# Will this change to a Trainium2 kernel pass its check?

The kernel runs 3 model parts in a row (fnetb, mingru, cerebras) on the 8 cores of one Trainium2 chip. It is written with Tile and Bass and kept as a source tree under src/, which a build step joins into one file. The check builds it, runs it in the instruction-level simulator with the race detector on, and compares the outputs with a reference. The source before the change passes.

## The change

~~~diff
--- a/src/cerebras/scores.py
+++ b/src/cerebras/scores.py
@@ -7,8 +7,8 @@
     env.put(spread_q=spread_q)
 def clear_weights(env):
     spread_p = [env.arena.take(f"cerebras.spread_p{head}") for head in range(2)]
-    for tile in spread_p:
-        env.nc.gpsimd.memset(tile[:].bitcast(F32), 0.0)
+    env.nc.scalar.memzero(spread_p[0][:].bitcast(F32))
+    env.nc.vector.memset(spread_p[1][:], 0.0)
     env.put(spread_p=spread_p)
 def spread_query(env):
     q, spread = env.get("q", "spread_q")
--- a/src/common/arena.py
+++ b/src/common/arena.py
@@ -13,8 +13,8 @@
 SIZE = {BF16: 2, F32: 4}
 BANK_BYTES = 2048
 BANKS = {
-    "time": (0, 1), "mix": (2, 3, 4), "width": (5, 6),
-    "columns": (7,), "rows": (0, 1), "heads": (6,), "place": (2,),
+    "time": (0, 1), "mix": (6, 7, 0),
+    "columns": (1,), "rows": (0, 1), "heads": (6,), "place": (2,),
     "turn": (4, 5, 2, 3), "keys": (6, 7, 0, 1),
     "up": (0, 1, 2, 3), "gate": (0, 1), "update": (2, 3),
     "ends": (4, 5),
--- a/src/common/consts.py
+++ b/src/common/consts.py
@@ -61,11 +61,12 @@
         env = self.env
         table = env.nc.inline_tensor(place_table(), name="places")
         number = self.number(env.nc.scalar)
-        self.x_own = env.arena.take("fnetb.x_own")
+        self.x_rows = env.arena.take("fnetb.x_rows")
         self.place_row = env.arena.take("const.place_row", parts=1)
         sem = env.tc.alloc_semaphore("place")
-        with env.tc.tile_critical(done={(sem, 32): [self.place_row[:], self.x_own[:]]}):
-            env.nc.scalar.dma_start(out=self.x_own[:], in_=env.ins["fnetb_x"][bass.ds(number * P, P), :]).then_inc(sem, 16)
+        pair = env.ins["fnetb_x"][bass.ds(number // 2 * (2 * P), 2 * P), :].rearrange("(s p) d -> p s d", s=2)
+        with env.tc.tile_critical(done={(sem, 32): [self.place_row[:], self.x_rows[:]]}):
+            env.nc.scalar.dma_start(out=self.x_rows[:], in_=pair).then_inc(sem, 16)
             env.nc.scalar.dma_start(out=self.place_row[:], in_=table[bass.ds(number, 1), :]).then_inc(sem, 16)
     def spread_place(self):
         nc, arena = self.env.nc, self.env.arena
--- a/src/common/halves.py
+++ b/src/common/halves.py
@@ -1,15 +1,16 @@
 from src.common.env import ALU
 from src.common.pipeline import copied, products, uses
+from src.common.products import add_to
 CHUNK = 384
 WIDTH = 2 * CHUNK
 OWN, OTHER = 0, 1
 COLS = [slice(c * CHUNK, (c + 1) * CHUNK) for c in range(2)]
-def half_sums(env, mine, part, reads, rest=None, rest_reads=(), mark=None):
-    port, theirs = env.exchange.port, env.get("theirs")
+def half_sums(env, mine, part, reads, rest=None, rest_reads=(), mark=None, into="theirs"):
+    port, theirs = env.exchange.port, env.get(into)
     mine = env.arena.take(mine)
     copied(env, "other", CHUNK, [(part(OTHER, cols), mine[:, cols]) for cols in COLS], uses(read=reads(OTHER), written=[mine]))
-    port.go(port.swap("theirs", mine[:]))
-    port.receive("theirs", 16)
+    port.go(port.swap(into, mine[:]))
+    port.receive(into, 16)
     if mark:
         spot = env.arena.small("spot", [1])
         env.marks.set(mark, env.nc.gpsimd.tensor_copy(spot[:], theirs[:, 0:1]))
@@ -25,4 +26,7 @@
 def add_halves(env, own, theirs, out):
     for ps, cols in zip(own, COLS):
         env.nc.vector.tensor_tensor(out[:, cols], ps, theirs[:, cols], ALU.add)
+def complete(env, own, theirs):
+    for ps, cols in zip(own, COLS):
+        add_to(env, ps, env.consts.ident[:], theirs[:, cols])
 
--- a/src/fnetb/config.py
+++ b/src/fnetb/config.py
@@ -4,6 +4,8 @@
 EPS = 1e-6
 BLOCKS = WIDTH // 128
 TIME_BLOCKS = TOKENS // 128
+HALF_WIDTH = WIDTH // 2
+HALF_BLOCKS = HALF_WIDTH // 128
 HALF_HIDDEN = HIDDEN // 2
 HIDDEN_BLOCKS = HALF_HIDDEN // 128
 CHUNK = 384
@@ -11,7 +13,10 @@
     "fnetb_w_m0up": (None, "hbm"),
     "fnetb_b_m0up": ("hbm",),
     "fnetb_w_m0down": ("hbm", None),
-    "fnetb_cos_t": (("core_a", "core_b", "hbm"), None),
-    "fnetb_sin_t": (("core_a", "core_b", "hbm"), None),
+    "fnetb_x": (None, "hbm"),
+    "fnetb_cos_d": ("hbm", None),
+    "fnetb_sin_d": ("hbm", None),
+    "fnetb_cos_t": (("core_a", "core_b"), None),
+    "fnetb_sin_t": (("core_a", "core_b"), None),
 }
 
--- a/src/fnetb/loads.py
+++ b/src/fnetb/loads.py
@@ -2,16 +2,16 @@
 from src.common.vectors import spread_row
 def load_transform(env):
     take, ins, stream = env.arena.take, env.ins, env.stream
-    time, x, width = take("fnetb.time"), env.arena.take_all("fnetb.x"), env.arena.take_all("fnetb.width")
-    stream.load(time, [(time[:, i, :], ins[name][:, :]) for i, name in enumerate(("fnetb_cos_t", "fnetb_sin_t"))])
+    time, x, width = take("fnetb.time"), env.arena.take_all("fnetb.x"), take("fnetb.width")
+    tokens = [ins[name].rearrange("(s p) t -> p s t", s=2) for name in ("fnetb_cos_t", "fnetb_sin_t")]
+    stream.load(time, [(time[:, i], tokens[i]) for i in range(2)])
     rows = ins["fnetb_x"].rearrange("(p k) d -> p k d", p=P)
     for i, tile in enumerate(x):
-        stream.load(tile, [(tile[:], rows[:, 2 * i : 2 * i + 2, :])])
+        stream.load(tile, [(tile[:], rows[:, 4 * i : 4 * i + 4, :])])
     rows = [ins[name].rearrange("(p k) d -> p k d", p=P) for name in ("fnetb_cos_d", "fnetb_sin_d")]
-    for i, tile in enumerate(width):
-        stream.load(tile, [(tile[:, j], rows[j][:, 2 * i : 2 * i + 2, :]) for j in range(2)])
+    stream.load(width, [(width[:, i], rows[i]) for i in range(2)])
     env.consts.number(env.nc.sync)
-    env.put(time=time, x=x, width=width, x_own=env.consts.x_own)
+    env.put(time=time, x=x, width=width)
 def load_up(env):
     env.put(fnetb_w_up=env.stream.rows("fnetb.w_up", "fnetb_w_m0up"))
 def load_down(env):
--- a/src/fnetb/norm_a.py
+++ b/src/fnetb/norm_a.py
@@ -1,19 +1,15 @@
 from src.common.env import P
-from src.common.halves import OTHER, OWN
+from src.common.halves import OWN
 from src.common.norms import center, mean_and_rstd
 from src.common.turns import turn_out
 from src.common.vectors import keep_columns
 from src.fnetb.config import BLOCKS, CHUNK, EPS
 def norm_a(env):
-    x, x1, normed = env.get("mixed_x"), env.arena.take_all("fnetb.x1"), env.arena.take("fnetb.normed")
-    theirs, h = env.arena.take("fnetb.theirs"), env.arena.take("mingru.h")
-    port = env.exchange.begin(x1=x1[OTHER][:], theirs=theirs[:], h=h[:, OTHER, :])
+    x, x1, normed, port = *env.get("mixed_x", "x1"), env.arena.take("fnetb.normed"), env.exchange.port
     moments, rstd = mean_and_rstd(env, x, EPS)
     center(env, [normed[:, c * CHUNK : (c + 1) * CHUNK] for c in range(2)], x, moments, rstd)
-    keep_columns(env)
     outs = [x1[OWN][:, m * P : (m + 1) * P] for m in range(BLOCKS)]
     turn_out(env, normed[:], outs, "fnetb_g_a0", "fnetb_b_a0")
     port.go(port.swap("x1", x1[OWN][:]))
     port.receive("x1", 16)
-    env.put(x1=x1, theirs=theirs, mingru_h=h)
 
--- a/src/fnetb/plan.py
+++ b/src/fnetb/plan.py
@@ -1,12 +1,14 @@
 from src.common.env import BF16, F32
-from src.fnetb.config import BLOCKS, HALF_HIDDEN, HIDDEN_BLOCKS, TIME_BLOCKS, TOKENS, WIDTH
+from src.fnetb.config import BLOCKS, HALF_BLOCKS, HALF_HIDDEN, HALF_WIDTH, HIDDEN_BLOCKS, TIME_BLOCKS, TOKENS, WIDTH
 PLAN = {
-    "x": ("key", 0, [2, WIDTH], BF16, 4),
-    "width": ("key", 12288, [2, 2, WIDTH], BF16, 3),
-    "time": ("key", 30720, [2, TOKENS], BF16),
-    "turned_time": ("key", 34816, [TIME_BLOCKS, 256], BF16),
-    "x_own": ("key", 38912, [WIDTH], BF16),
-    "mixed": ("key", 40448, [BLOCKS, 256], BF16),
+    "time": ("key", 0, [2, 2, TOKENS], BF16),
+    "x": ("key", 8192, [TIME_BLOCKS // 2, HALF_WIDTH], BF16, 2),
+    "width": ("key", 14336, [2, HALF_BLOCKS, WIDTH], BF16),
+    "turned_time": ("key", 23552, [TIME_BLOCKS, 512], BF16),
+    "mixed": ("key", 31744, [HALF_BLOCKS, 2, 2, 128], BF16),
+    "x_rows": ("key", 34816, [2, HALF_WIDTH], BF16),
+    "residual": ("key", 36352, [2, WIDTH], BF16),
+    "theirs_x": ("act", 16896, [WIDTH], BF16),
     "w_up": ("val", 0, [2, HALF_HIDDEN], BF16, BLOCKS // 2),
     "w_down": ("val", 18432, [4, WIDTH], BF16, HIDDEN_BLOCKS // 4),
     "normed": ("act", 0, [WIDTH], BF16),
--- a/src/fnetb/transform.py
+++ b/src/fnetb/transform.py
@@ -1,37 +1,60 @@
+from concourse import bass
 from src.common.env import ACT, P
+from src.common.halves import OTHER, complete, half_sums
 from src.common.products import every
 from src.common.turns import turn_blocks
-from src.fnetb.config import BLOCKS, CHUNK, TIME_BLOCKS
+from src.common.vectors import keep_columns, spread_columns
+from src.fnetb.config import HALF_BLOCKS, HALF_WIDTH, TIME_BLOCKS, WIDTH
+EARLY = TIME_BLOCKS - 2
+def begin(env):
+    x1, h = env.arena.take_all("fnetb.x1"), env.arena.take("mingru.h")
+    theirs_x, theirs = env.arena.take("fnetb.theirs_x"), env.arena.take("fnetb.theirs")
+    env.exchange.begin(theirs_x=theirs_x[:], x1=x1[OTHER][:], theirs=theirs[:], h=h[:, OTHER, :])
+    env.put(x1=x1, theirs_x=theirs_x, theirs=theirs, mingru_h=h)
+def place(parity, half):
+    return 1 - parity if half else parity
 def turn_time(env):
     nc, time = env.nc, env.get("time")
     turned = env.arena.take("fnetb.turned_time")
-    for i in range(2):
-        ps = turn_blocks(env, "time", i, [time[:, i, every(TIME_BLOCKS, k)] for k in range(TIME_BLOCKS)])
-        nc.vector.tensor_copy(turned[:, :, i * P : (i + 1) * P], ps[:])
+    for i in range(4):
+        ps = turn_blocks(env, "time", i, [time[:, i // 2, i % 2, every(TIME_BLOCKS, k)] for k in range(TIME_BLOCKS)])
+        out = turned[:, :, i * P : (i + 1) * P]
+        nc.scalar.activation(out, ps[:], ACT.Copy) if i % 2 else nc.vector.tensor_copy(out, ps[:])
     env.put(turned_time=turned)
 def mix_time(env):
-    nc = env.nc
-    x, turned = env.get("x", "turned_time")
-    sums = [env.arena.bank("mix", j, [2, 256]) for j in range(3)]
-    for k in range(TIME_BLOCKS):
-        for m in range(BLOCKS):
-            nc.tensor.matmul(sums[m // 2][:, m % 2, :], x[k // 2][:, k % 2, every(BLOCKS, m)], turned[:, k, :],
-                             start=k == 0 and m % 2 == 0, stop=k == TIME_BLOCKS - 1 and m % 2 == 1)
+    nc, (x, turned) = env.nc, env.get("x", "turned_time")
+    sums = [env.arena.bank("mix", m, [4, P]) for m in range(HALF_BLOCKS)]
+    order = [(k, m) for k in range(EARLY) for m in range(HALF_BLOCKS)]
+    order += [(k, m) for m in range(HALF_BLOCKS) for k in range(EARLY, TIME_BLOCKS)]
+    for k, m in order:
+        nc.tensor.matmul(sums[m][:].rearrange("p s t -> p (s t)"), x[k // 4][:, k % 4, every(HALF_BLOCKS, m)], turned[:, k, :],
+                         start=k == 0, stop=k == TIME_BLOCKS - 1)
     mixed = env.arena.take("fnetb.mixed")
-    for j in range(3):
-        nc.vector.tensor_copy(mixed[:, 2 * j : 2 * j + 2, :P], sums[j][:, :, :P])
-        nc.scalar.activation(mixed[:, 2 * j : 2 * j + 2, P:], sums[j][:, :, P:], ACT.Copy, scale=-1.0)
+    for m in range(HALF_BLOCKS):
+        for half in range(2):
+            to = bass.ds(place(env.consts.parity(nc.vector), half), 1)
+            nc.vector.tensor_copy(mixed[:, m, 0, to], sums[m][:, half : half + 1, :])
+        for half in range(2):
+            to = bass.ds(place(env.consts.parity(nc.scalar), half), 1)
+            nc.scalar.activation(mixed[:, m, 1, to], sums[m][:, 2 + half : 3 + half, :], ACT.Copy, scale=-1.0)
     env.put(mixed=mixed)
+def place_residual(env):
+    nc, rows = env.nc, env.consts.x_rows
+    residual, parity = env.arena.take("fnetb.residual"), env.consts.parity(nc.vector)
+    nc.vector.memset(residual[:], 0.0)
+    flat = residual[:].rearrange("p s d -> p (s d)")
+    for half in range(2):
+        first = place(parity, half) * WIDTH + parity * HALF_WIDTH
+        nc.vector.tensor_copy(flat[:, bass.ds(first, HALF_WIDTH)], rows[:, half, :])
+    env.put(residual=residual)
 def mix_width(env):
-    x_own, mixed, width = env.get("x_own", "mixed", "width")
-    outs = [env.arena.bank("width", c) for c in range(2)]
-    cols = [slice(c * CHUNK, (c + 1) * CHUNK) for c in range(2)]
-    for m in range(BLOCKS):
-        for i in range(2):
-            for c in range(2):
-                env.nc.tensor.matmul(outs[c][:, :CHUNK], mixed[:, m, i * P : (i + 1) * P], width[m // 2][:, i, m % 2, cols[c]],
-                                     start=m == 0 and i == 0, stop=False)
-    for c in range(2):
-        env.nc.tensor.matmul(outs[c][:, :CHUNK], env.consts.ident[:], x_own[:, cols[c]], start=False, stop=True)
-    env.put(mixed_x=[out[:, :CHUNK] for out in outs])
+    mixed, width, residual, c = *env.get("mixed", "width", "residual"), env.consts
+    def part(slot, cols):
+        pairs = [(mixed[:, m, i, slot, :], width[:, i, m, cols]) for m in range(HALF_BLOCKS) for i in range(2)]
+        return [*pairs, (c.ident[:], residual[:, slot, cols])]
+    own, theirs = half_sums(env, "fnetb.mine", part, lambda slot: [mixed, width, residual, c.ident], into="theirs_x")
+    spread_columns(env)
+    keep_columns(env)
+    complete(env, own, theirs)
+    env.put(mixed_x=own)
 
--- a/src/schedule.py
+++ b/src/schedule.py
@@ -18,12 +18,12 @@
 from src.common.halves import OTHER, OWN
 from src.common.outputs import store_columns, store_tokens
 from src.common.tables import load_table, start_block, warm_up
-from src.common.vectors import spread_columns
 from src.fnetb import loads as fnetb_loads
 from src.fnetb.down import down as fnetb_down
 from src.fnetb.norm_a import norm_a as fnetb_norm_a
 from src.fnetb.norm_b import norm_b
-from src.fnetb.transform import mix_time, mix_width, turn_time
+from src.fnetb.transform import begin as begin_layers
+from src.fnetb.transform import mix_time, mix_width, place_residual, turn_time
 from src.fnetb.up import up as fnetb_up
 from src.mingru import loads as mingru_loads
 from src.mingru.chain import scans, send_ends, start_states
@@ -50,13 +50,15 @@
 def warm(products, turn=0):
     return lambda env: warm_up(env, products, turn)
 STAGES = (
+    ("f.begin", begin_layers),
     ("f.load", fnetb_loads.load_transform),
     ("short", depth(3)),
     ("f.load", fnetb_loads.load_up),
     ("f.load", fnetb_loads.load_down),
     ("m.load", mingru_loads.load_gates),
-    ("warm", warm(36)),
+    ("warm", warm(28)),
     ("f.turn", turn_time),
+    ("f.residual", place_residual),
     ("f.mix_time", mix_time),
     ("f.mix_width", mix_width),
     ("c.load", keys_in(0, 2)),
@@ -64,8 +66,6 @@
     ("c.load", keys_in(2, 4)),
     ("m.load", mingru_loads.load_gate),
     ("c.load", keys_in(4, 7)),
-    ("f.columns", spread_columns),
-    ("warm", warm(16, 1)),
     ("f.norm_a", fnetb_norm_a),
     ("table", table(ACT.Gelu_apprx_tanh)),
     ("f.up", fnetb_up),
@@ -98,28 +98,31 @@
     ("c.keys", keys_turned(8, "aa")),
     ("m.norm_m", lambda env: mingru_norm_m(env, keys_turned(10, "aaa"), warm(30))),
     ("c.load", keys_in(8, 12)),
-    ("c.load", values_in(0, 4)),
+    ("c.load", values_in(0, 5)),
+    ("c.load", values_in(9, 11)),
     ("m.begin", begin_down),
     ("m.gate_up", gate_up),
     ("c.clear", clear_query),
     ("m.down", mingru_down),
     ("c.keys", keys_turned(13, "adadada")),
+    ("c.load", values_in(11, 12)),
     ("c.hand_over", hand_over),
     ("c.keys", keys_turned(20, "adad")),
     ("c.clear", clear_slots),
     ("warm", warm(12)),
     ("c.norm_a", cerebras_norm_a),
     ("hold", hold("x")),
-    ("c.load", values_in(4, 5)),
-    ("c.load", values_in(9, 12)),
+    ("short", depth(1)),
     ("c.load", cerebras_loads.load_out),
-    ("c.clear", clear_weights),
+    ("c.load", lambda env: cerebras_loads.load_up(env, 0)),
+    ("short", depth(3)),
     ("c.query", start_block),
     ("c.query", query_and_key),
     ("c.query", spread_query),
     ("c.new", new_scores),
     ("c.begin", begin_mix),
     ("table", table(ACT.Exp)),
+    ("c.clear", clear_weights),
     ("c.scores", lambda env: scores(env, 0)),
     ("c.scores", lambda env: scores(env, 1)),
     ("c.softmax", lambda env: exponentials(env, 0)),
@@ -136,12 +139,9 @@
     ("c.bias", cerebras_loads.spread_bias_down),
     ("warm", warm(40)),
     ("c.out", cerebras_out),
-    ("hold", hold("mix")),
-    ("c.load", lambda env: cerebras_loads.load_up(env, 0, 3)),
     ("warm", warm(74)),
     ("c.norm_m", cerebras_norm_m),
     ("hold", hold("x2")),
-    ("c.load", lambda env: cerebras_loads.load_up(env, 3)),
     ("c.load", cerebras_loads.load_down),
     ("c.begin", begin_parts),
     ("c.up", cerebras_up),
~~~

## Review

The diff moves loads in the schedule: values_in(4, 5) and values_in(9, 12) go earlier, load_up(env, 0) loses its range and now precedes the query, clear_weights goes after the Exp table, and a depth(1) and a second depth(3) are new. Which stages stand around these loads, and what do depth, hold and values_in do in src/schedule.py?

~~~text
$ cat -n src/schedule.py | sed -n '34,113p'
34	from src.mingru.norm_m import norm_m as mingru_norm_m
35	from src.mingru.out_proj import begin as begin_out
36	from src.mingru.out_proj import out_proj
37	from src.mingru.recurrence import finish_scans, side_branch, weigh_scans
38	def keys_in(first, last):
39	    return lambda env: load_keys(env, range(first, last))
40	def keys_turned(first, engines):
41	    return lambda env: turn_keys(env, range(first, first + len(engines)), engines)
42	def values_in(first, last):
43	    return lambda env: load_values(env, range(first, last))
44	def hold(mark):
45	    return lambda env: env.stream.hold(mark)
46	def depth(loads):
47	    return lambda env: env.stream.shorten(loads)
48	def table(function):
49	    return lambda env: load_table(env, function)
50	def warm(products, turn=0):
51	    return lambda env: warm_up(env, products, turn)
52	STAGES = (
53	    ("f.load", fnetb_loads.load_transform),
54	    ("short", depth(3)),
55	    ("f.load", fnetb_loads.load_up),
56	    ("f.load", fnetb_loads.load_down),
57	    ("m.load", mingru_loads.load_gates),
58	    ("warm", warm(36)),
59	    ("f.turn", turn_time),
60	    ("f.mix_time", mix_time),
61	    ("f.mix_width", mix_width),
62	    ("c.load", keys_in(0, 2)),
63	    ("m.load", mingru_loads.load_side_and_out),
64	    ("c.load", keys_in(2, 4)),
65	    ("m.load", mingru_loads.load_gate),
66	    ("c.load", keys_in(4, 7)),
67	    ("f.columns", spread_columns),
68	    ("warm", warm(16, 1)),
69	    ("f.norm_a", fnetb_norm_a),
70	    ("table", table(ACT.Gelu_apprx_tanh)),
71	    ("f.up", fnetb_up),
72	    ("f.down", fnetb_down),
73	    ("f.rows", fnetb_loads.spread_rows),
74	    ("m.place", lambda env: env.consts.spread_place()),
75	    ("table", table(ACT.Silu)),
76	    ("c.keys", keys_turned(0, "aa")),
77	    ("m.load", mingru_loads.load_up_and_down),
78	    ("c.load", values_in(5, 9)),
79	    ("f.norm_b", norm_b),
80	    ("m.place", lambda env: env.consts.keep_place()),
81	    ("m.norm_a", lambda env: mingru_norm_a(env, keys_turned(2, "aa"))),
82	    ("m.scans", lambda env: scans(env, OWN)),
83	    ("m.begin", begin_out),
84	    ("m.scans", lambda env: scans(env, OTHER)),
85	    ("m.side", lambda env: side_branch(env, 0, 2)),
86	    ("m.ends", send_ends),
87	    ("m.side", lambda env: side_branch(env, 2, 6)),
88	    ("m.weigh", weigh_scans),
89	    ("c.bias", cerebras_loads.pick_biases),
90	    ("c.keys", keys_turned(4, "aaaa")),
91	    ("m.start", start_states),
92	    ("c.load", keys_in(7, 8)),
93	    ("c.load", cerebras_loads.load_q),
94	    ("c.load", cerebras_loads.load_kv),
95	    ("m.finish", finish_scans),
96	    ("m.out", out_proj),
97	    ("hold", hold("m.theirs")),
98	    ("c.keys", keys_turned(8, "aa")),
99	    ("m.norm_m", lambda env: mingru_norm_m(env, keys_turned(10, "aaa"), warm(30))),
100	    ("c.load", keys_in(8, 12)),
101	    ("c.load", values_in(0, 4)),
102	    ("m.begin", begin_down),
103	    ("m.gate_up", gate_up),
104	    ("c.clear", clear_query),
105	    ("m.down", mingru_down),
106	    ("c.keys", keys_turned(13, "adadada")),
107	    ("c.hand_over", hand_over),
108	    ("c.keys", keys_turned(20, "adad")),
109	    ("c.clear", clear_slots),
110	    ("warm", warm(12)),
111	    ("c.norm_a", cerebras_norm_a),
112	    ("hold", hold("x")),
113	    ("c.load", values_in(4, 5)),
~~~

Lines 44-47 show that hold passes a mark to stream.hold and depth calls stream.shorten; values_in(0, 4), line 101, comes after hold("m.theirs") at line 97. From env.stream.hold and env.stream.shorten in lines 45 and 47: how does src/common/stream.py order loads, which queue carries them, and what makes a load wait?

~~~text
$ cat -n src/common/stream.py | sed -n '1,70p'
1	from src.common.env import P
2	from src.common.ordering import wait_for
3	FIRST_DEPTH, DEPTH = 8, 3
4	RUN = 2048
5	class Stream:
6	    def __init__(self, env):
7	        self.env = env
8	        self.ring = [env.tc.alloc_semaphore(f"stream_{i}") for i in range(FIRST_DEPTH)]
9	        self.turn = 0
10	        self.depth, self.run = FIRST_DEPTH, None
11	        self.holder = None
12	    def shorten(self, depth=DEPTH):
13	        self.depth, self.run = depth, RUN
14	    def hold(self, mark):
15	        self.holder = self.env.marks[mark]
16	    def load(self, tile, pieces):
17	        tc, sem = self.env.tc, self.ring[self.turn % self.depth]
18	        self.turn += 1
19	        with tc.tile_critical(done={(sem, 16 * len(pieces)): [tile[:]]}):
20	            section = tc.active_crit_inst
21	            for out, in_ in pieces:
22	                self.env.nc.sync.dma_start(out=out, in_=in_, max_dma_last_dim=self.run).then_inc(sem, 16)
23	        if self.holder is not None:
24	            wait_for(self.env, section, self.holder, "the stream is held")
25	            self.holder = None
26	    def rows(self, name, source, first=0, last=None):
27	        weight = name if isinstance(name, Weight) else Weight(self.env, name)
28	        rows = self.env.ins[source].rearrange("(p k) n -> p k n", p=P)
29	        for i in range(first, len(weight.tiles) if last is None else last):
30	            at = i * weight.per
31	            self.load(weight.tiles[i], [(weight.tiles[i][:], rows[:, at : at + weight.per, :])])
32	        return weight
33	class Weight:
34	    def __init__(self, env, name):
35	        self.tiles = env.arena.take_all(name)
36	        self.per = self.tiles[0].shape[1]
37	    def __getitem__(self, k):
38	        return self.tiles[k // self.per][:, k % self.per, :]
~~~

Stream lines 16-25 show that loads go out on nc.sync inside tile_critical, that the semaphore is ring[turn % depth], and that only the first load after hold gets the extra wait. Lines 114 on of src/schedule.py were not shown; the diff has load_up there after hold("x"). Names such as cerebras.spread_p0 come through env.arena: which bytes do the planned tiles get in src/cerebras/plan.py?

~~~text
$ cat -n src/cerebras/plan.py | sed -n '1,60p'
1	from src.cerebras.config import BLOCKS, COLS, CORE_HIDDEN, HALF_WIDTH, HIDDEN_BLOCKS, WIDTH
2	from src.common.env import BF16, F32
3	STATS = 12
4	PLAN = {
5	    "keys_full": ("key", 0, [128, 128], BF16),
6	    "keys_shared": ("key", 32768, [64, 128], BF16),
7	    "raw_key": ("key", 32768, [16, 128], BF16, 4),
8	    "raw_val": ("val", 36864, [16, 128], BF16, 3),
9	    "raw_wa": ("wa", 18432, [16, 128], BF16, 4),
10	    "values": ("val", 0, [2, 8, 128], BF16, 12),
11	    "w_q": ("wa", 0, [BLOCKS, 256], BF16),
12	    "w_k": ("wa", 6144, [BLOCKS, 256], BF16),
13	    "w_v": ("wa", 12288, [BLOCKS, 256], BF16),
14	    "w_up": ("wb", 12288, [2, CORE_HIDDEN], BF16, BLOCKS // 2),
15	    "w_down": ("wa", 0, [2, WIDTH], BF16, HIDDEN_BLOCKS // 2),
16	    "spread_q": ("wb", 0, [6144], BF16),
17	    "spread_p0": ("wa", 18432, [4096], BF16),
18	    "spread_p1": ("wa", 26624, [2048], BF16),
19	    "w_o": ("wb", 30720, [BLOCKS, COLS], BF16),
20	    "head_bias": ("const", 6144, [2, 2], F32),
21	    "head_rows": ("const", 6176, [2, 128], BF16),
22	    "x": ("act", 0, [COLS], BF16),
23	    "columns": ("act", 12288, [HALF_WIDTH // 128, 128], BF16),
24	    "own_columns": ("act", 21504, [HALF_WIDTH // 128, 128], BF16),
25	    "normed": ("act", 23040, [HALF_WIDTH], BF16),
26	    "q": ("act", 3072, [2, 128], BF16),
27	    "k": ("act", 3584, [2, 128], BF16),
28	    "v": ("act", 4096, [2, 128], F32),
29	    "scratch": ("act", 5120, [128], F32),
30	    "h": ("act", 6144, [2, BLOCKS, 128], BF16),
31	    "weights": ("act", 22912, [8, 16, 8], BF16, 2),
32	    "mix": ("act", 14336, [2, 128], BF16),
33	    "mix_turned": ("act", 14848, [COLS], BF16),
34	    "all_mix": ("act", 15360, [8, COLS], BF16),
35	    "x2": ("act", 18432, [COLS], F32),
36	    "x2_short": ("act", 19200, [COLS + STATS], BF16),
37	    "all_x2": ("act", 19616, [8, COLS + STATS], BF16),
38	    "normed_m": ("act", 22912, [WIDTH], BF16),
39	    "h_m": ("act", 6144, [BLOCKS, 128], BF16),
40	    "hidden": ("act", 9216, [HIDDEN_BLOCKS, 128], BF16),
41	    "parts": ("act", 10752, [8, COLS], BF16),
42	    "partial": ("act", 26112, [WIDTH], BF16),
43	    "y": ("act", 3456, [COLS], BF16),
44	    "box": ("act", 19584, [8, COLS], BF16),
45	    "bias_down": ("const", 6720, [COLS], F32),
46	}
~~~

The diff's fnetb plan puts tiles in the key, act and val regions; the overlap question needs each region's tiles in every plan. Which other plan lines place a tile in one of these regions, and at which offsets?

~~~text
$ grep -rnE '"(key|act|val|[a-z]+)", [0-9]+, \[|^[A-Z_]+ = |REGION' src
src/main.py:15:PLANS = {"const": CONST_PLAN, "fnetb": FNETB_PLAN, "mingru": MINGRU_PLAN, "cerebras": CEREBRAS_PLAN}
src/schedule.py:52:STAGES = (
src/common/halves.py:3:CHUNK = 384
src/common/halves.py:4:WIDTH = 2 * CHUNK
src/common/halves.py:6:COLS = [slice(c * CHUNK, (c + 1) * CHUNK) for c in range(2)]
src/common/arena.py:4:ZONES = {
src/common/arena.py:13:SIZE = {BF16: 2, F32: 4}
src/common/arena.py:14:BANK_BYTES = 2048
src/common/arena.py:15:BANKS = {
src/common/stream.py:4:RUN = 2048
src/common/tables.py:1:BLOCK = 256
src/common/consts.py:6:NOT_BEFORE = 8
src/common/consts.py:7:PLAN = {
src/common/consts.py:8:    "ident": ("const", 0, [P], BF16),
src/common/consts.py:9:    "ident32": ("const", 256, [P], F32),
src/common/consts.py:10:    "ones": ("const", 768, [P], BF16),
src/common/consts.py:11:    "columns": ("const", 1024, [COLUMNS], F32),
src/common/consts.py:12:    "rows": ("const", 1536, [sum(n for _, n in ROWS)], BF16),
src/common/consts.py:13:    "place_row": ("const", 7488, [NOT_BEFORE], F32),
src/common/consts.py:14:    "minus_half": ("const", 7520, [1], F32),
src/common/consts.py:15:    "place_short": ("const", 7552, [NOT_BEFORE], BF16),
src/common/consts.py:16:    "place": ("const", 7584, [NOT_BEFORE], F32),
src/common/consts.py:17:    "own_column": ("const", 7616, [8], BF16),
src/common/consts.py:18:    "narrow": ("act", 6144, [6 * P], BF16),
src/common/consts.py:19:    "wide": ("act", 7680, [12 * P], BF16),
src/common/consts.py:20:    "by_block": ("wb", 16384, [12 * P], BF16),
src/common/consts.py:21:    "heads": ("act", 29440, [P], BF16),
src/common/consts.py:22:    "zeros": ("zero", 0, [192], BF16),
src/common/consts.py:23:    "early_rows": ("wb", 30208, [sum(n for _, n in EARLY_ROWS)], BF16),
src/common/consts.py:74:        self.place_sums = arena.bank("place", 0, [NOT_BEFORE])
src/common/vectors.py:4:PACKS = {
src/common/vectors.py:9:COLUMNS = sum(blocks * pitch for blocks, pitch, _ in PACKS.values())
src/common/vectors.py:10:ROWS = (
src/common/vectors.py:13:HEADS = ("cerebras_b_q", "cerebras_b_k")
src/common/vectors.py:14:EARLY_ROWS = (("fnetb_g_b0", 768), ("fnetb_b_b0", 768))
src/common/vectors.py:38:    v.sums = env.arena.bank("columns", 0, [COLUMNS], BF16)
src/common/vectors.py:65:    turned = env.arena.bank("heads", 0, [2, 3], dtype=BF16)
src/common/turns.py:3:SHARE = {6: "dadada", 12: "dadadaddadad"}
src/common/env.py:5:ALU = mybir.AluOpType
src/common/env.py:6:ACT = mybir.ActivationFunctionType
(189 lines in all)
~~~

The grep gave only consts offsets and not the full placement list, so that question stays open. src/cerebras/plan.py lines 8 to 10, 17 and 18 put raw_val over values 9 to 11 and spread_p over raw_wa. How does src/common/arena.py, changed by the diff, turn overlapping plan bytes and banks into waits?

~~~text
$ cat -n src/common/arena.py | sed -n '1,80p'
1	from math import prod
2	from concourse import bass
3	from src.common.env import BF16, F32, P
4	ZONES = {
5	    "const": (0, 8192),
6	    "key": (8192, 49152),
7	    "val": (57344, 49152),
8	    "wa": (106496, 36864),
9	    "wb": (143360, 36864),
10	    "act": (180224, 30720),
11	    "zero": (210944, 384),
12	}
13	SIZE = {BF16: 2, F32: 4}
14	BANK_BYTES = 2048
15	BANKS = {
16	    "time": (0, 1), "mix": (2, 3, 4), "width": (5, 6),
17	    "columns": (7,), "rows": (0, 1), "heads": (6,), "place": (2,),
18	    "turn": (4, 5, 2, 3), "keys": (6, 7, 0, 1),
19	    "up": (0, 1, 2, 3), "gate": (0, 1), "update": (2, 3),
20	    "ends": (4, 5),
21	    "other": (2, 3), "own": (4, 5),
22	    "query": (0, 1), "key": (4, 5), "new": (6, 7), "scores": (2, 3), "value": (0, 1), "weights": (4, 5),
23	    "attended": (0, 1), "mixed": (6, 7), "out": (0,), "down": (4, 5, 6), "sum": (0,), "bias": (7,), "warm": (7, 1),
24	}
25	class Arena:
26	    def __init__(self, tc, stack, plans):
27	        self.sbuf = stack.enter_context(tc.tile_pool(name="arena", bufs=1))
28	        self.psum = stack.enter_context(tc.tile_pool(name="banks", bufs=1, space=bass.MemoryType.PSUM))
29	        self.small_pool = stack.enter_context(tc.tile_pool(name="small", bufs=2))
30	        self.plan = {f"{layer}.{name}": spec for layer, plan in plans.items() for name, spec in plan.items()}
31	        for name, (zone, at, shape, dtype, *copies) in self.plan.items():
32	            need = prod(shape) * SIZE[dtype] * (copies[0] if copies else 1)
33	            assert at % 32 == 0 and at + need <= ZONES[zone][1], f"{name} does not fit in zone {zone}: {at} + {need}"
34	        self.serial = 0
35	    def label(self, name):
36	        self.serial += 1
37	        return f"{name.replace('.', '_')}_{self.serial}"
38	    def take(self, name, copy=0, parts=P):
39	        zone, at, shape, dtype, *copies = self.plan[name]
40	        assert copy < (copies[0] if copies else 1)
41	        offset = ZONES[zone][0] + at + copy * prod(shape) * SIZE[dtype]
42	        label = self.label(name)
43	        return self.sbuf.tile([parts, *shape], dtype, name=label, tag=label, offset=offset)
44	    def take_all(self, name):
45	        return [self.take(name, i) for i in range(self.plan[name][4])]
46	    def bank(self, purpose, turn=0, shape=(512,), dtype=F32, parts=P):
47	        assert prod(shape) * SIZE[dtype] <= BANK_BYTES
48	        label = self.label(f"ps_{purpose}")
49	        bank = BANKS[purpose][turn % len(BANKS[purpose])]
50	        return self.psum.tile([parts, *shape], dtype, name=label, tag=label, offset=bank * BANK_BYTES)
51	    def small(self, tag, shape, dtype=F32, parts=P):
52	        return self.small_pool.tile([parts, *shape], dtype, name=tag, tag=tag)
~~~

src/common/arena.py lines 38-50 give planned tiles and banks a fixed offset, and nothing there waits; ordering is left to the tile pools. Hazards: mingru.h, now taken at the first stage, if it meets consts.narrow and wide (act 6144, 7680); theirs_x bytes shared; values 9 to 11 over raw_val; load_up over wb tiles still live; spread_p clearing; banks. Which mingru tiles share these bytes in src/mingru/plan.py?

~~~text
$ cat -n src/mingru/plan.py | sed -n '1,60p'
1	from src.common.env import BF16, F32
2	from src.mingru.config import BLOCKS, HALF_HIDDEN, HALF_INNER, HIDDEN_BLOCKS, INNER_BLOCKS, WIDTH
3	SCAN = [INNER_BLOCKS, 2, 128]
4	PLAN = {
5	    "w_f": ("wa", 0, [3, HALF_INNER], BF16, BLOCKS // 3),
6	    "w_u": ("wa", 9216, [3, HALF_INNER], BF16, BLOCKS // 3),
7	    "w_y": ("wa", 18432, [3, HALF_INNER], BF16, BLOCKS // 3),
8	    "w_o": ("wa", 27648, [3, WIDTH], BF16, INNER_BLOCKS // 3),
9	    "w_gate": ("wb", 0, [3, HALF_HIDDEN], BF16, BLOCKS // 3),
10	    "w_up": ("wb", 12288, [3, HALF_HIDDEN], BF16, BLOCKS // 3),
11	    "w_down": ("wb", 24576, [4, WIDTH], BF16, HIDDEN_BLOCKS // 4),
12	    "keep": ("val", 0, SCAN, F32),
13	    "runs": ("val", 6144, [2, *SCAN], F32),
14	    "rest": ("val", 18432, [128], F32, 2),
15	    "side": ("val", 0, [2, 128], BF16, INNER_BLOCKS),
16	    "trail": ("val", 3072, [INNER_BLOCKS, 128], BF16, 2),
17	    "ends": ("const", 7648, [2, INNER_BLOCKS, 2], F32),
18	    "factors": ("const", 7744, [INNER_BLOCKS, 8], F32),
19	    "fold": ("const", 7936, [INNER_BLOCKS, 8], F32),
20	    "start": ("const", 8128, [2, INNER_BLOCKS], F32),
21	    "all_ends": ("act", 3072, [4, 128], F32),
22	    "ends_rows": ("act", 5120, [128], F32),
23	    "normed": ("act", 0, [WIDTH], BF16),
24	    "h": ("act", 21504, [2, WIDTH], BF16),
25	    "mine": ("act", 12288, [WIDTH], BF16),
26	    "theirs": ("act", 15360, [WIDTH], BF16),
27	    "sum": ("act", 18432, [WIDTH], F32),
28	    "normed_m": ("act", 1536, [WIDTH], BF16),
29	    "h_m": ("act", 24576, [WIDTH], BF16, 2),
30	    "hidden": ("act", 6144, [HIDDEN_BLOCKS, 128], BF16, 2),
31	    "mine_m": ("act", 13824, [WIDTH], BF16),
32	    "theirs_m": ("act", 16896, [WIDTH], BF16),
33	    "y": ("act", 29184, [WIDTH], BF16),
34	}
~~~

src/mingru/plan.py line 24 puts mingru.h at act 21504, away from act 6144 and 7680; theirs_m, line 32, takes the bytes of theirs_x. Values 9 and 10 over raw_val[0] and raw_val[1] remain: from load_keys, turn_keys and raw_val, which keys lie in raw_val, and who takes w_up?

~~~text
$ grep -rnE 'raw_|def load_keys|def turn_keys|def load_values|take_all\("cerebras|spread_p|\.marks|load_up|memzero|fnetb\.(theirs|x1|mine|h|sum)|"(x1|theirs|mine|h|hidden|normed[_a-z]*|sum[_a-z]*|own[_a-z]*)": \("act", [0-9]+, \[(WIDTH|BLOCKS|HALF_WIDTH|HIDDEN_BLOCKS)' src
src/schedule.py:55:    ("f.load", fnetb_loads.load_up),
src/schedule.py:74:    ("m.place", lambda env: env.consts.spread_place()),
src/schedule.py:77:    ("m.load", mingru_loads.load_up_and_down),
src/schedule.py:140:    ("c.load", lambda env: cerebras_loads.load_up(env, 0, 3)),
src/schedule.py:144:    ("c.load", lambda env: cerebras_loads.load_up(env, 3)),
src/common/halves.py:15:        env.marks.set(mark, env.nc.gpsimd.tensor_copy(spot[:], theirs[:, 0:1]))
src/common/stream.py:15:        self.holder = self.env.marks[mark]
src/common/consts.py:70:    def spread_place(self):
src/common/env.py:14:        self.marks = Marks()
src/fnetb/down.py:14:    env.put(fnetb_sums=half_sums(env, "fnetb.mine", part, lambda slot: [hidden[slot], *w_down.tiles], rest,
src/fnetb/norm_a.py:8:    x, x1, normed = env.get("mixed_x"), env.arena.take_all("fnetb.x1"), env.arena.take("fnetb.normed")
src/fnetb/norm_a.py:9:    theirs, h = env.arena.take("fnetb.theirs"), env.arena.take("mingru.h")
src/fnetb/plan.py:12:    "normed": ("act", 0, [WIDTH], BF16),
src/fnetb/plan.py:13:    "x1": ("act", 3072, [WIDTH], BF16, 2),
src/fnetb/plan.py:14:    "hidden": ("act", 6144, [HIDDEN_BLOCKS, 128], BF16, 2),
src/fnetb/plan.py:15:    "mine": ("act", 12288, [WIDTH], BF16),
src/fnetb/plan.py:16:    "theirs": ("act", 15360, [WIDTH], BF16),
src/fnetb/plan.py:17:    "sum": ("act", 18432, [WIDTH], F32),
src/fnetb/up.py:7:    c, (x1, w_up), hidden = env.consts, env.get("x1", "fnetb_w_up"), env.arena.take_all("fnetb.hidden")
src/fnetb/loads.py:15:def load_up(env):
src/fnetb/norm_b.py:8:    total, y = env.arena.take("fnetb.sum"), env.arena.take("fnetb.y")
src/mingru/plan.py:23:    "normed": ("act", 0, [WIDTH], BF16),
src/mingru/plan.py:25:    "mine": ("act", 12288, [WIDTH], BF16),
src/mingru/plan.py:26:    "theirs": ("act", 15360, [WIDTH], BF16),
src/mingru/plan.py:27:    "sum": ("act", 18432, [WIDTH], F32),
src/mingru/plan.py:28:    "normed_m": ("act", 1536, [WIDTH], BF16),
src/mingru/plan.py:30:    "hidden": ("act", 6144, [HIDDEN_BLOCKS, 128], BF16, 2),
src/mingru/loads.py:10:def load_up_and_down(env):
src/cerebras/norm_m.py:9:    env.marks.set("x2", nc.vector.bn_aggr(moments[:], all_x2[:, :, COLS:].bitcast(F32)))
src/cerebras/mix.py:12:    values, spread = env.get("values"), env.get("spread_p")[head]
src/cerebras/norm_a.py:18:            env.marks.set("x", done)
src/cerebras/plan.py:7:    "raw_key": ("key", 32768, [16, 128], BF16, 4),
src/cerebras/plan.py:8:    "raw_val": ("val", 36864, [16, 128], BF16, 3),
src/cerebras/plan.py:9:    "raw_wa": ("wa", 18432, [16, 128], BF16, 4),
src/cerebras/plan.py:17:    "spread_p0": ("wa", 18432, [4096], BF16),
src/cerebras/plan.py:18:    "spread_p1": ("wa", 26624, [2048], BF16),
src/cerebras/plan.py:24:    "own_columns": ("act", 21504, [HALF_WIDTH // 128, 128], BF16),
src/cerebras/plan.py:25:    "normed": ("act", 23040, [HALF_WIDTH], BF16),
src/cerebras/plan.py:38:    "normed_m": ("act", 22912, [WIDTH], BF16),
src/cerebras/plan.py:40:    "hidden": ("act", 9216, [HIDDEN_BLOCKS, 128], BF16),
(54 lines in all)
~~~

The cut list gave no cerebras loader, so the raw_val question stays open; it showed fnetb.x1 at act 3072 and fnetb.theirs at 15360, so theirs_x 16896 to 18432 meets none of them. From cerebras_loads in src/schedule.py: how does load_up behave with first 0 and no last?

~~~text
$ cat -n src/cerebras/loads.py | sed -n '1,70p'
1	from concourse import bass
2	from src.common.env import P
3	from src.common.vectors import spread_row, turn_heads
4	def load_projection(env, name):
5	    tile = env.arena.take(f"cerebras.{name}")
6	    rows = env.ins[f"cerebras_{name}"].rearrange("(k p) n -> p k n", p=P)
7	    full = bass.ds(env.consts.parity(env.nc.sync) * (2 * P), P)
8	    env.stream.load(tile, [(tile[:, :, :P], rows[:, :, full]), (tile[:, :, P:], rows[:, :, P : 2 * P])])
9	    env.put(**{f"cerebras_{name}": tile})
10	def load_q(env):
11	    load_projection(env, "w_q")
12	def load_kv(env):
13	    load_projection(env, "w_k")
14	    load_projection(env, "w_v")
15	def load_out(env):
16	    tile = env.arena.take("cerebras.w_o")
17	    env.stream.load(tile, [(tile[:], env.ins["cerebras_w_o"].rearrange("(h p) n -> p h n", p=P))])
18	    env.put(cerebras_w_o=tile)
19	def load_up(env, first, last=None):
20	    weight = env.get("cerebras_w_up") if first else "cerebras.w_up"
21	    env.put(cerebras_w_up=env.stream.rows(weight, "cerebras_w_up", first, last))
22	def load_down(env):
23	    env.put(cerebras_w_down=env.stream.rows("cerebras.w_down", "cerebras_w_down"))
24	def pick_biases(env):
25	    nc, consts = env.nc, env.consts
26	    parity = consts.parity(nc.vector)
27	    bias, rows = env.arena.take("cerebras.head_bias"), env.arena.take("cerebras.head_rows", parts=1)
28	    heads = turn_heads(env)
29	    nc.vector.tensor_copy(bias[:, :, 0:1], heads[:, :, bass.ds(parity * 2, 1)])
30	    nc.vector.tensor_copy(bias[:, :, 1:2], heads[:, :, 1:2])
31	    three = consts.row("cerebras_b_v")
32	    nc.vector.tensor_copy(rows[:, 0, :], three[:, bass.ds(parity * (2 * P), P)])
33	    nc.vector.tensor_copy(rows[:, 1, :], three[:, P : 2 * P])
34	    env.put(head_bias=bias, head_rows=rows)
35	def spread_bias_down(env):
36	    tile = env.arena.take("cerebras.bias_down")
37	    spread_row(env, "cerebras_b_down", tile, "bias")
38	    env.put(bias_down=tile)
~~~

src/cerebras/loads.py lines 19-21 and src/common/stream.py lines 26-36 show that first 0 takes the whole cerebras.w_up set and that no last loads each of its tiles; raw key and value loads are not in these lines. From load_keys, load_values and turn_keys in src/schedule.py: which file defines them, and which raw tile holds which key?

~~~text
$ grep -rnE . src/cerebras/keys.py
grep: src/cerebras/keys.py: No such file or directory
~~~

The file src/cerebras/keys.py does not exist, so the raw-tile question is not answered. From load_keys, load_values and turn_keys in src/schedule.py lines 38-43: in which file and on which lines under src/cerebras are raw tiles and values taken, indexed and loaded?

~~~text
$ grep -rnE 'raw_(key|val|wa)"|raw|RAW|def (load_keys|turn_keys|load_values|hand_over|clear_slots)|stream\.load|take\(.*values|take\(.*keys|values\[|"values"' src/cerebras
src/cerebras/mix.py:12:    values, spread = env.get("values"), env.get("spread_p")[head]
src/cerebras/mix.py:22:                              values[chunk][:, place, j, :], octet == 0 and j == 0, octet == per_group - 1 and j == 7))
src/cerebras/mix.py:23:    products(env, steps, uses(read=[spread, *(values[i] for i in sorted(used))], written=[ps]))
src/cerebras/norm_a.py:4:def clear_slots(env):
src/cerebras/hand_over.py:6:def hand_over(env):
src/cerebras/plan.py:7:    "raw_key": ("key", 32768, [16, 128], BF16, 4),
src/cerebras/plan.py:8:    "raw_val": ("val", 36864, [16, 128], BF16, 3),
src/cerebras/plan.py:9:    "raw_wa": ("wa", 18432, [16, 128], BF16, 4),
src/cerebras/plan.py:10:    "values": ("val", 0, [2, 8, 128], BF16, 12),
src/cerebras/cache.py:7:RAW = [("raw_key", 0), ("raw_key", 1), ("raw_key", 2), ("raw_key", 3), ("raw_val", 0), ("raw_val", 1), ("raw_val", 2),
src/cerebras/cache.py:8:       ("raw_key", 0), ("raw_wa", 0), ("raw_wa", 1), ("raw_wa", 2), ("raw_wa", 3)]
src/cerebras/cache.py:14:def load_values(env, chunks):
src/cerebras/cache.py:17:        tile = env.arena.take("cerebras.values", chunk)
src/cerebras/cache.py:18:        env.live.setdefault("values", {})[chunk] = tile
src/cerebras/cache.py:23:        env.stream.load(tile, [(tile[:, o].rearrange("p j e -> p (j e)"), rows[o]) for o in range(OCTETS)])
src/cerebras/cache.py:24:def load_keys(env, chunks):
src/cerebras/cache.py:26:        name, slot = RAW[chunk]
src/cerebras/cache.py:28:        env.live.setdefault("raw_keys", {})[chunk] = tile
src/cerebras/cache.py:34:            env.stream.load(tile, [(tile[:, 8 * i : 8 * i + 8].rearrange("p t e -> p (t e)"), keys[first + i]) for i in range(2)])
src/cerebras/cache.py:36:            env.stream.load(tile, [(tile[:], head[:, 16 * chunk : 16 * (chunk + 1), :])])
src/cerebras/cache.py:37:def turn_keys(env, groups, engines):
src/cerebras/cache.py:38:    keys, raw = env.live.setdefault("keys", {}), env.get("raw_keys")
src/cerebras/cache.py:43:            keys[head] = env.arena.take(("cerebras.keys_full", "cerebras.keys_shared")[head])
src/cerebras/cache.py:44:        turned = turn_blocks(env, "keys", group, [raw[chunk][:, 8 * half + t, :] for t in range(8)])
src/cerebras/loads.py:8:    env.stream.load(tile, [(tile[:, :, :P], rows[:, :, full]), (tile[:, :, P:], rows[:, :, P : 2 * P])])
src/cerebras/loads.py:17:    env.stream.load(tile, [(tile[:], env.ins["cerebras_w_o"].rearrange("(h p) n -> p h n", p=P))])
~~~

src/cerebras/cache.py lines 7-8 and 26 put chunks 4, 5, 6 in raw_val 0, 1, 2; groups two per chunk are likely, from half on line 44, and schedule lines 98-99 turn 8 to 12, before the place where the diff loads values 9 and 10. The diff also clears spread_p0 with nc.scalar.memzero: where does lib/concourse define memzero, and does its line show how the scalar engine writes the zeros?

~~~text
$ grep -rnE 'memzero|def memset|memset_zero|fill_zero' lib/concourse
(library or docs, not printed)
~~~

lib/concourse/bass_primitives_rust.pyi lines 458-460 and 749-751 declare memset and memzero, act_sets.py lists a zero-fill in many tables; how scalar fills is not shown. Values 4 is at val 16384 to 20480, over mingru runs and rest of src/mingru/plan.py lines 13-14: where in src are those tiles and the by_block, narrow and wide tiles taken or fetched, and where are parity and begin defined?

~~~text
$ grep -rnE 'mingru\.(runs|rest|keep|w_up|w_down)"|get\(.*"(runs|rest|mingru_w_up|mingru_w_down)"|const\.(by_block|narrow|wide|early_rows)|def (parity|add_to|receive|swap|begin|go|number)\b|(runs|rest) = ' src
src/common/products.py:7:def add_to(env, out, left, right):
src/common/consts.py:54:    def number(self, engine):
src/common/consts.py:58:    def parity(self, engine):
src/common/vectors.py:22:    tiles = [take("const.early_rows", parts=1), take("const.rows", parts=1)]
src/common/exchange.py:17:    def begin(self, **buffers):
src/common/exchange.py:32:    def go(self, *moves):
src/common/exchange.py:43:    def receive(self, dst, total):
src/common/exchange.py:45:    def swap(self, dst, src):
src/mingru/down.py:5:def begin(env):
src/mingru/down.py:10:    hidden, w_down = env.get("hidden", "mingru_w_down")
src/mingru/chain.py:12:    ends, runs, parity = *env.get("ends", "runs"), env.consts.parity(nc.vector)
src/mingru/recurrence.py:18:        env.put(keep=take("mingru.keep"), runs=take("mingru.runs"), half_bias=bias)
src/mingru/recurrence.py:19:    keep, runs, bias = env.get("keep", "runs", "half_bias")
src/mingru/recurrence.py:33:            rest = take("mingru.rest", (c // 2 + slot) % 2)
src/mingru/recurrence.py:52:    side, runs = env.get("side", "runs")
src/mingru/recurrence.py:57:    runs, start = env.get("runs", "start")
src/mingru/out_proj.py:6:def begin(env):
src/mingru/gate_up.py:7:    h, w_gate, w_up = env.get("mingru_h_m", "mingru_w_gate", "mingru_w_up")
src/cerebras/down.py:4:def begin(env):
src/cerebras/mix.py:7:def begin(env):
~~~

The last grep placed keep, runs and rest in src/mingru/recurrence.py and runs also in src/mingru/chain.py; gate_up.py line 7 and down.py line 10 fetch w_gate, w_up and w_down. Parity and begin have definitions; it printed no take line for by_block, narrow or wide. Open are semaphore reuse under depth(1), the exchange handshake, and scalar memzero. Does the changed kernel pass the check?

## Verdict

1. The change splits the first transform between paired cores, begins the exchange earlier, and moves cerebras loads and clears. 2. Before, values 4 and 9 to 11 followed hold("x"). Now values 9 and 10 follow keys_turned(10, "aaa"). cache.py lines 7-8 map chunks 4, 5, 6 to raw_val 0, 1, 2; with two groups per chunk (likely), raw_val 0 and 1 end with group 11 and raw_val 2 with 13, before values 11. 3. Values 4, val 16384 to 20480, lies over runs and rest. The printed takes and fetches are in chain.py and recurrence.py, likely finished by finish_scans at schedule line 95, before line 101. 4. cerebras.w_up starts at wb 12288, over mingru.w_up and w_down; gate_up.py and down.py fetch those, and their stages, lines 103 and 105, precede the load. 5. theirs_x, act 16896 to 18432, lies between fnetb.theirs (ends 16896) and fnetb.sum (starts 18432); mingru.theirs_m reuses it later. 6. stream.py lines 17-25 pick ring[turn % depth]: depth(1) reuses one semaphore for successive loads. That tile_critical orders each reuse is likely but unread, so a semaphore race stays open; it weighs most. 7. Also open: the exchange handshake in begin, scalar memzero, the scheduler's treatment of overlapping tiles, PSUM readers of the changed banks. No read line makes any of them fire, so the likely outcome is that it passes.

Forecast: passes.

## The check

~~~text
tile_stack_fnetb_mingru_cerebras.py: 50 modules, 1685 lines
Relative error of output 0 in the simulator: 3.777e-03
Relative error of output 1 in the simulator: 6.192e-03
Relative error of output 2 in the simulator: 7.321e-03
1 passed
~~~

## What the pass rests on

The check passed with errors of 3.777e-03, 6.192e-03 and 7.321e-03. Groups two per chunk was only likely, and the diff's split of values 9 to 10 and 11 rests on it. From cache.py lines 14-44 in the earlier grep: which chunk does each group read?

~~~text
$ cat -n src/cerebras/cache.py | sed -n '1,60p'
1	from concourse import bass
2	from src.common.env import ACT
3	from src.common.turns import turn_blocks
4	OCTETS = 2
5	FULL = 8
6	KEY_CHUNKS = (8, 4)
7	RAW = [("raw_key", 0), ("raw_key", 1), ("raw_key", 2), ("raw_key", 3), ("raw_val", 0), ("raw_val", 1), ("raw_val", 2),
8	       ("raw_key", 0), ("raw_wa", 0), ("raw_wa", 1), ("raw_wa", 2), ("raw_wa", 3)]
9	def one_head(env, source, shared):
10	    parity = env.consts.parity(env.nc.sync)
11	    if shared:
12	        return source[bass.ds(parity * 64, 64), 1:2, :, :].rearrange("n o t e -> (n o) t e")
13	    return source[:, bass.ds(parity * 2, 1), :, :].rearrange("n o t e -> (n o) t e")
14	def load_values(env, chunks):
15	    n = 8 * OCTETS
16	    for chunk in chunks:
17	        tile = env.arena.take("cerebras.values", chunk)
18	        env.live.setdefault("values", {})[chunk] = tile
19	        shared = chunk >= FULL
20	        first = n * (chunk - FULL * shared)
21	        head = one_head(env, env.ins["cerebras_v_past"], shared)[first : first + n]
22	        rows = head.rearrange("(o s) (i j) e -> o i s (j e)", s=8, j=8)
23	        env.stream.load(tile, [(tile[:, o].rearrange("p j e -> p (j e)"), rows[o]) for o in range(OCTETS)])
24	def load_keys(env, chunks):
25	    for chunk in chunks:
26	        name, slot = RAW[chunk]
27	        tile = env.arena.take(f"cerebras.{name}", slot)
28	        env.live.setdefault("raw_keys", {})[chunk] = tile
29	        shared = chunk >= KEY_CHUNKS[0]
30	        head = one_head(env, env.ins["cerebras_k_past"], shared)
31	        if shared:
32	            keys = head.rearrange("n (h g t) e -> g n h (t e)", h=2, t=8)
33	            first = 2 * (chunk - KEY_CHUNKS[0])
34	            env.stream.load(tile, [(tile[:, 8 * i : 8 * i + 8].rearrange("p t e -> p (t e)"), keys[first + i]) for i in range(2)])
35	        else:
36	            env.stream.load(tile, [(tile[:], head[:, 16 * chunk : 16 * (chunk + 1), :])])
37	def turn_keys(env, groups, engines):
38	    keys, raw = env.live.setdefault("keys", {}), env.get("raw_keys")
39	    for group, engine in zip(groups, engines, strict=True):
40	        chunk, half = divmod(group, 2)
41	        head = int(chunk >= KEY_CHUNKS[0])
42	        if head not in keys:
43	            keys[head] = env.arena.take(("cerebras.keys_full", "cerebras.keys_shared")[head])
44	        turned = turn_blocks(env, "keys", group, [raw[chunk][:, 8 * half + t, :] for t in range(8)])
45	        first = 8 * (group - 2 * KEY_CHUNKS[0] * head)
46	        if head:
47	            out = keys[1][:].rearrange("p n (h t) -> p n h t", h=2)[:, :, :, first : first + 8]
48	            source = turned[:].rearrange("p t (n h) -> p n h t", h=2)
49	        else:
50	            out, source = keys[0][:, :, first : first + 8], turned[:].rearrange("p t n -> p n t")
51	        env.nc.vector.tensor_copy(out, source) if engine == "d" else env.nc.scalar.activation(out, source, ACT.Copy)
~~~

The order of the value loads against the turned keys is the candidate for removal. A removed order could fail at the build or in the run. From sbuf.tile with offset= in arena.py line 43: which lines of lib/concourse/tile.py treat a new tile over an older one?

~~~text
$ grep -rnE 'overlap|waiting for tile slot|released|release_before|def release' lib/concourse/tile.py
(library or docs, not printed)
~~~

cache.py line 40 divides group by 2, so groups 12 and 13 read chunk 6, raw_val[2]; the printed lines of tile.py did not show what a new tile over an older one does to later accesses. From those printed lines, the stubs of the Rust parts may say: which lib/concourse lines name tile slots, release of tiles at an offset, or deadlock?

~~~text
$ grep -rnE 'tile slot|slot.*releas|releas.*(slot|tile)|[Dd]eadlock.*(tile|schedul)|offset.*overlap|overlap.*(tile|slot|offset)' lib/concourse
(library or docs, not printed)
~~~

A stub line speaks of slot waits and byte waits with a releaser, and tile_autobufs.py line 3614 holds a message on live tiles that overlap. That message may decide whether loading values 11 before group 13 reads raw_val[2] is refused. Which condition raises it, in lines around 3614?

~~~text
$ cat -n lib/concourse/tile_autobufs.py | sed -n '3565,3632p'
(library or docs, not printed)
~~~

Lines 3592-3619 of tile_autobufs.py show that _LiveBytes.alloc raises it when, in the derive sweep, a tile lands on the bytes of a live one: its writers would then have to await a release that comes later in the schedule. tile_scheduler.py line 103 documents the deadlock dump. Do those lines show whether the scheduler holds instructions in program order per engine when a tile waits for its bytes?

~~~text
$ cat -n lib/concourse/tile_scheduler.py | sed -n '100,178p'
(library or docs, not printed)
~~~

The lines of tile_scheduler.py gave the deadlock report, not the order kept on an engine, so that stays open. cache.py lines 40-51 and the engine string at schedule line 106 show that scalar copies groups 13, 15, 17 and 19, and plan.py lines 9 and 17 put spread_p0 over raw_wa 0 and 1. What does the check say when clear_weights precedes those groups?

The change clears spread_p0 on scalar, and its place after the turned keys keeps that write behind groups 16 to 19, which read chunks 8 and 9 in raw_wa 0 and 1, the bytes of spread_p0. With clear_weights ahead of group 13, memzero should wait for those reads. The keys banks are four (arena.py line 18), so group 17 needs the bank of group 13, whose copy stands behind memzero on scalar. If scalar keeps program order, which is likely but unread, Tile's scheduler should find that cycle.

~~~diff
--- a/src/schedule.py
+++ b/src/schedule.py
@@ -104,6 +104,7 @@
     ("m.gate_up", gate_up),
     ("c.clear", clear_query),
     ("m.down", mingru_down),
+    ("c.clear", clear_weights),
     ("c.keys", keys_turned(13, "adadada")),
     ("c.load", values_in(11, 12)),
     ("c.hand_over", hand_over),
@@ -122,7 +123,6 @@
     ("c.new", new_scores),
     ("c.begin", begin_mix),
     ("table", table(ACT.Exp)),
-    ("c.clear", clear_weights),
     ("c.scores", lambda env: scores(env, 0)),
     ("c.scores", lambda env: scores(env, 1)),
     ("c.softmax", lambda env: exponentials(env, 0)),
~~~

The build likely stops with a deadlock of Tile's scheduler waiting for a tile slot or release: memzero of spread_p0 waits for groups 16 to 19, and group 17 waits for a scalar copy behind memzero.

~~~text
tile_stack_fnetb_mingru_cerebras.py: 50 modules, 1685 lines
E   concourse.bass_interp.DeadlockException: Deadlock detected!
E   Tile cerebras_spread_p0_223_3454 (needed by I-3456, InstActivation from src/cerebras/scores.py:10) is waiting for a slot of tag 'cerebras_spread_p0_223' (without tag= or offset=, a tile's tag is its name) of pool 'arena' (bufs=1); live tiles on the bytes of that tag's free slots: cerebras_raw_wa_197_2879, cerebras_raw_wa_198_2885.
E   Tile cerebras_spread_p1_224_3455 (needed by I-3457, InstMemset from src/cerebras/scores.py:11) is waiting for a slot of tag 'cerebras_spread_p1_224' (without tag= or offset=, a tile's tag is its name) of pool 'arena' (bufs=1); live tiles on the bytes of that tag's free slots: cerebras_raw_wa_199_2891.
E   Tile ps_keys_230_3500 (needed by I-3501, InstMatmult from src/common/turns.py:8) is waiting for a slot of tag 'ps_keys_230' (without tag= or offset=, a tile's tag is its name) of pool 'banks' (bufs=1); live tiles on the bytes of that tag's free slots: ps_keys_225_3459.
E   If tiles on the same bytes must be live at the same time, give one of them other bytes, for example with offset= or a larger ring window.
Core 0 deadlocked waiting for tile slot cerebras_spread_p0_223_3454 (space=SB, bytes=1048576, tag=Some("cerebras_spread_p0_223_arena_95")) in I-3456
Core 0 deadlocked waiting for tile slot cerebras_spread_p1_224_3455 (space=SB, bytes=524288, tag=Some("cerebras_spread_p1_224_arena_95")) in I-3457
Core 0 deadlocked waiting for tile slot ps_keys_230_3500 (space=PSUM, bytes=262144, tag=Some("ps_keys_230_banks_98")) in I-3501
(cores stuck: [0]; every core's waits and its program are in check.log)
1 failed
~~~

## Why

In the version that passed, clear_weights in src/schedule.py stands after the turns of groups 13 to 23. Its scalar memzero writes spread_p0, on the bytes of raw_wa 0 and 1, which groups 16 to 19 read. With the clear ahead of group 13, the build deadlocked: spread_p0 waited for two live raw_wa tiles, and ps_keys_230 for ps_keys_225. By the take order in cache.py these are likely the banks of groups 17 and 13, the latter to be copied by scalar. The try moved both clears, and spread_p1 also waited, so it does not isolate the scalar one. No run varies the moved value loads, depth(1) or the earlier exchange.begin on their own. In these runs, clearing spread_p after the turns that read raw_wa held, and clearing it before group 13 deadlocked.

Read before the verdict: src/schedule.py:34-113, src/common/stream.py:1-70, src/cerebras/plan.py:1-60, src/common/arena.py:1-80, src/mingru/plan.py:1-60, src/cerebras/loads.py:1-70.
